# Will this change to a Trainium2 kernel pass its check?

The kernel runs 3 model parts in a row (gptneo, difft, gpt2xl) on the 8 cores of one Trainium2 chip. It is written with Tile and Bass and kept as a source tree under src/, which a build step joins into one file. The check builds it, runs it in the instruction-level simulator with the race detector on, and compares the outputs with a reference. The source before the change passes.

## The change

~~~diff
--- a/src/difft/enter.py
+++ b/src/difft/enter.py
@@ -4,16 +4,17 @@
 from src.common.world import ACT, ALU, AX
 from src.difft.config import CHUNKS, CUT, EPS, HEAD_GAIN, KT, PIECES, WIDTH
 from src.difft.plan import P
-def constants(k):
+def load(k):
     nc, a, ins = k.nc, k.arena, k.ins
     consts.averager(k, "d_mean", WIDTH)
     for n in ("cos", "sin"):
         nc.gpsimd.dma_start(out=a.new(f"d_{n}")[:], in_=ins[P + n][:, :].rearrange("(j p) e -> p j e", p=128))
-    gh, ghb = a.new("d_gh"), a.new("d_ghb")
-    nc.gpsimd.dma_start(out=ghb[:], in_=ins[P + "g_h"][:].partition_broadcast(128))
-    nc.vector.tensor_scalar(out=gh[:], in0=ghb[:], scalar1=HEAD_GAIN, scalar2=None, op0=ALU.mult)
-    lam, x, c = a.new("d_lam"), a.new("d_lamx"), a.new("d_cut")
-    nc.gpsimd.dma_start(out=lam[:].rearrange("p a e -> p (a e)"), in_=ins[P + "lam"][:, :].flatten().partition_broadcast(128))
+    nc.gpsimd.dma_start(out=a.new("d_ghb")[:], in_=ins[P + "g_h"][:].partition_broadcast(128))
+    nc.gpsimd.dma_start(out=a.new("d_lam")[:].rearrange("p a e -> p (a e)"), in_=ins[P + "lam"][:, :].flatten().partition_broadcast(128))
+def constants(k):
+    nc, a = k.nc, k.arena
+    nc.vector.tensor_scalar(out=a.new("d_gh")[:], in0=a.get("d_ghb")[:], scalar1=HEAD_GAIN, scalar2=None, op0=ALU.mult)
+    lam, x, c = a.get("d_lam"), a.new("d_lamx"), a.new("d_cut")
     pairs = lam[:].rearrange("p (a b) e -> p a b e", b=2)
     nc.vector.tensor_tensor(out=x[:], in0=pairs[:, :, 0, :], in1=pairs[:, :, 1, :], op=ALU.mult)
     nc.vector.tensor_reduce(out=c[:, 0:2], in_=x[:], axis=AX.X, op=ALU.add)
--- a/src/difft/plan.py
+++ b/src/difft/plan.py
@@ -7,15 +7,15 @@
 def every(stage):
     return tuple(f"d{s}.{stage}" for s in CHUNKS)
 TILES = {
-    "d_mean": ([128, 128], F32, "d.const", every("mid")),
+    "d_mean": ([128, 128], F32, "d.load", every("mid")),
     "d_gh": ([128, DV], F32, "d.const", every("attn")),
-    "d_ghb": ([128, DV], BF16, "d.const", "d.const"),
-    "d_lam": ([128, 4, DQ], BF16, "d.const", "d.const"),
+    "d_ghb": ([128, DV], BF16, "d.load", "d.const"),
+    "d_lam": ([128, 4, DQ], BF16, "d.load", "d.const"),
     "d_lamx": ([128, 2, DQ], F32, "d.const", "d.const"),
     "d_cut": ([128, 4], F32, "d.const", every("attn")),
-    "d_cos": ([128, 4, 48], BF16, "d.const", every("qkv")),
-    "d_sin": ([128, 4, 48], BF16, "d.const", every("qkv")),
-    "d_h": ([128, KT, 128], BF16, "dA.qkv", every("qkv"), 2),
+    "d_cos": ([128, 4, 48], BF16, "d.load", every("qkv")),
+    "d_sin": ([128, 4, 48], BF16, "d.load", every("qkv")),
+    "d_h": ([128, KT, 128], BF16, "dA.qkv", every("qkv")),
     "d_rope": ([128, 2, 384], F32, "dA.qkv", every("qkv")),
     "d_qk": ([128, 2 * PAIR, DQ], BF16, "dA.qkv", every("qkv"), 2),
     "d_qT": ([DQ, PAIR, 512], BF16, "dA.qkv", every("attn")),
--- a/src/gptneo/config.py
+++ b/src/gptneo/config.py
@@ -7,6 +7,6 @@
 CHUNKS = {"A": A, "B": B}
 PARTS = {"A": A.part("gA", 0, 2), "B": B.part("gB", 2, 2), "C": B.part("gC", 4, 1)}
 PIECES = 2
-NORM_PIECES = 1
+NORM_PIECES = 2
 WHOLE = {"A": "gA", "B": "gB", "C": "gB"}
 
--- a/src/gptneo/mlp.py
+++ b/src/gptneo/mlp.py
@@ -3,17 +3,20 @@
 from src.common.spread import gathered
 from src.common.world import ACT, F32
 from src.gptneo.config import KT, MT, NORM_PIECES, PARTS, PIECES, WHOLE
+AHEAD = 2
 def up(k, chunk):
     nc, a, n = k.nc, k.arena, chunk.name
     hid, w, b = a.new(f"{n}_hid"), k.w["g_wup"], k.vec["gptneo_b_up"]
     x = gathered(k, n, KT, NORM_PIECES)
-    for m in range(MT):
-        out = a.bank("mm", [128, 8, chunk.own], F32)
+    for m0 in range(0, MT, AHEAD):
+        ms = range(m0, m0 + AHEAD)
+        outs = [a.bank("mm", [128, 8, chunk.own], F32) for _ in ms]
         for lo, hi in ((0, KT // 2), (KT // 2, KT)):
-            chain(nc, out, [(w(kt)[:, m * 128 : (m + 1) * 128], x(kt)) for kt in range(lo, hi)], lo == 0, hi == KT)
-            if hi == KT:
-                nc.scalar.activation(out=hid[:, m, :, :], in_=out, func=ACT.Gelu_apprx_tanh, bias=b[:, m : m + 1], scale=1.0)
-            yield
+            for m, out in zip(ms, outs):
+                chain(nc, out, [(w(kt)[:, m * 128 : (m + 1) * 128], x(kt)) for kt in range(lo, hi)], lo == 0, hi == KT)
+                if hi == KT:
+                    nc.scalar.activation(out=hid[:, m, :, :], in_=out, func=ACT.Gelu_apprx_tanh, bias=b[:, m : m + 1], scale=1.0)
+                yield
 def down(k, part):
     a = k.arena
     chunk, own = PARTS[part]
--- a/src/gptneo/norm.py
+++ b/src/gptneo/norm.py
@@ -18,7 +18,7 @@
 def standard(k, chunk):
     for j in chunk.range:
         xn = k.arena.new(f"g_xn{j}")
-        on = "a" if j == chunk.range[-1] else "v"
+        on = "v" if j == chunk.first else "a"
         standardize(k, k.arena.get(f"g_x{j}")[:], xn[:], 128, WIDTH, EPS, on, xn[:])
         yield
 def run(k, chunk):
--- a/src/order.py
+++ b/src/order.py
@@ -1,10 +1,11 @@
 START = """
 +g_x01 +g_gb +g_wq +g_wk +g_wv +g_x234 +g_xown
+d.load
 gA.stat gA.norm
-gA.qkv*2 gA.attn*1 gB.stat*1 gA.qkv*1 gA.attn*1 gA.qkv*1 gB.stat*1 gA.qkv*2 gB.stat
+gA.qkv*2 gA.attn*1 gB.stat*1 gA.qkv*1 gA.attn*1 gB.stat*1 gA.qkv*1 gA.attn*1 gA.qkv*2 gB.stat
 +g_wo +g_wup
-vec.turn gA.attn*2 gB.norm*5 gA.attn*1 gB.norm*5 gA.attn gB.norm
-g.own
+vec.turn gA.attn*1 gB.norm*5 gA.attn*1 gB.norm*5 gA.attn gB.norm
+g.own d.const
 gA.wo
 """
 REST = """
@@ -12,23 +13,23 @@
 gB.qkv*2 gB.attn*1 gB.qkv*1 gA.mid*2 gB.attn*1 gB.qkv*1 gA.mid gB.qkv
 gB.attn*2 gA.up*2 gB.attn*1 gA.up*2 gB.attn*1 gA.up*2 gB.attn*1 gA.up*2 gB.attn
 +d_wqkv +d_wo +d_wgu
-gB.wo d.const
-gA.up*6 gB.mid*1 gA.up gB.mid*1 gA.down*1 gB.mid gA.down
+gB.wo
+gA.up*6 gB.mid*1 gA.up gB.mid*1 gA.down*1 gB.mid gA.down*1
++d_wdown
+gA.down
 gB.up*4 gA.fin*2 gB.up*2 gA.fin*1 gB.up*6 dA.qkv*1 gB.up*2 dA.qkv gB.up
-+d_wdown
-dA.attn*1 gB.down*1 gA.fin*1 dA.attn*1 gB.down*1
-+x_k
-gA.fin dA.attn*1 gB.down*1 dA.attn gB.down*1 dA.wo gB.down
++x_k +x_wqkv
+dA.attn*1 gB.down*1 gA.fin*1 dA.attn*1 gB.down*1 gA.fin dA.attn*1 gB.down*1 dA.attn gB.down*1 dA.wo gB.down
 gC.down*2 dA.mid*1 gC.down*1 dA.mid gC.down
-+x_wqkv
-gB.fin*2 x.cache*2 gB.fin*1 dA.up*2 gC.fin*2 dA.up gC.fin*1 dA.down
-x.cache*3 dB.qkv*2 dA.fin*1 dB.attn*1 dB.qkv dA.fin dB.attn*1 dC.qkv*1 dB.attn*1 dC.qkv gB.fin
-+x_wo x.bias
+gB.fin*2 x.cache*3 gB.fin*1 x.cache*4 dA.up*2 gC.fin*2 dA.up gC.fin*1 dA.down
++x_wo
+dB.qkv*2 dA.fin*1 dB.attn*1 dB.qkv dA.fin dB.attn*1 dC.qkv*1 dB.attn*1 dC.qkv gB.fin
+x.bias
 dC.attn*1 dB.attn*1 gC.fin x.qkv*1 dC.attn*1 dB.attn dC.attn*1
 +x_v
-dB.wo x.qkv dC.attn x.cache
+dB.wo x.qkv dC.attn
+dC.wo x.cache
 +x_wup
-dC.wo
 x.attn*2 dB.mid*1 x.attn*1 dB.mid x.attn*2 dC.mid*1 x.attn*1
 +x_wdown
 dC.mid x.attn
@@ -37,9 +38,8 @@
 dB.down
 x.up
 dC.down
-dB.fin
 x.down
-dC.fin
+dB.fin*1 dC.fin dB.fin
 x.fin
 """
 TEXTS = (START, REST)
--- a/src/stages.py
+++ b/src/stages.py
@@ -99,6 +99,8 @@
         head, what = name.split(".")
         if head == "vec":
             return once(lambda: (k.vec.turn(0), k.vec.turn(1)))
+        if name == "d.load":
+            return once(lambda: d_enter.load(k))
         if name == "d.const":
             return once(lambda: d_enter.constants(k))
         if head == "x":
~~~

## Review

The change adds a stage d.load after the first line of loads, makes d_h single-buffered, splits the norm exchange in two and reorders many stages. Which files make up src/?

~~~text
$ wc -l src/*
    1 src/NAME
  206 src/build.py
   86 src/common/arena.py
    1 src/common/bass_.py
   57 src/common/colnorm.py
   23 src/common/consts.py
   24 src/common/ctx.py
   19 src/common/exchange.py
   23 src/common/order.py
   31 src/common/partial.py
    9 src/common/pipeline.py
   28 src/common/rownorm.py
   19 src/common/rows.py
   17 src/common/rsqrt.py
   10 src/common/softmax.py
   23 src/common/spread.py
   75 src/common/stream.py
   14 src/common/total.py
   27 src/common/vectors.py
   35 src/common/world.py
   48 src/difft/attention.py
    8 src/difft/config.py
   30 src/difft/enter.py
   12 src/difft/finish.py
   23 src/difft/mlp.py
   54 src/difft/plan.py
   17 src/difft/proj.py
   41 src/difft/qkv.py
   76 src/gpt2xl/attention.py
   44 src/gpt2xl/cache.py
    8 src/gpt2xl/config.py
   40 src/gpt2xl/enter.py
   60 src/gpt2xl/mlp.py
   15 src/gpt2xl/norm.py
   57 src/gpt2xl/plan.py
   33 src/gptneo/attention.py
   11 src/gptneo/config.py
   14 src/gptneo/finish.py
   21 src/gptneo/mlp.py
   49 src/gptneo/norm.py
   51 src/gptneo/plan.py
   17 src/gptneo/proj.py
   17 src/gptneo/qkv.py
    8 src/main.py
   45 src/order.py
   45 src/schedule.py
  108 src/stages.py
 1680 total
~~~

The listing shows 1680 lines over 47 files; the stage order sits in src/order.py. Which mm banks and which program order does src/schedule.py give the stages?

~~~text
$ cat -n src/schedule.py | sed -n '1,45p'
1	from contextlib import ExitStack
2	from src import order, stages
3	from src.common import colnorm, consts, rownorm, rsqrt, vectors
4	from src.common.arena import Arena
5	from src.common.ctx import Ctx
6	from src.common.order import finished, parse, play
7	from src.common.stream import Stream
8	from src.common.vectors import Vectors
9	from src.common.world import ENGINES
10	from src.difft import enter as d_enter
11	from src.difft import plan as d_plan
12	from src.gpt2xl import enter as x_enter
13	from src.gpt2xl import plan as x_plan
14	from src.gptneo import plan as g_plan
15	BANKS = {"mm": (0, 3, 1), "at": (3, 3, 1), "tp": (6, 2, 1)}
16	ORDERED = ({ENGINES.PE, ENGINES.Activation, ENGINES.DVE, ENGINES.SP}, {ENGINES.PE})
17	def tables():
18	    return [consts.TILES, rownorm.TILES, colnorm.TILES, rsqrt.TILES, vectors.TILES, g_plan.TILES, d_plan.TILES, x_plan.TILES]
19	def constants(k):
20	    ins = k.ins
21	    consts.identity(k, "ident")
22	    consts.masks(k)
23	    k.vec = Vectors(k)
24	    named = lambda layer, names: {layer + n: ins[layer + n] for n in names}
25	    k.vec.load(0, named(g_plan.P, g_plan.VECTORS) | named(d_plan.P, d_plan.VECTORS))
26	    k.vec.load(1, named(x_plan.P, x_plan.VECTORS))
27	    consts.averager(k, "g_mean", 2048)
28	def run(tc, ins, outs):
29	    parts = [parse(t) for t in order.TEXTS]
30	    places = sum(parts, [])
31	    arena = Arena(tc, places, tables(), BANKS)
32	    k = Ctx(tc, ins, outs, arena)
33	    with ExitStack() as stack:
34	        arena.open(stack)
35	        stream = Stream(k)
36	        k.w = stream.weights
37	        for loads in (g_plan.loads, d_plan.loads, x_plan.loads):
38	            loads(stream, ins)
39	        with tc.nc.named_scope("start"):
40	            constants(k)
41	        live, stage = {}, stages.make(k, stream)
42	        for part, engines in zip(parts, ORDERED):
43	            with tc.manual_schedule(engines=engines):
44	                play(k, part, stage, live)
45	        finished(live)
~~~

The change drops d_h to one buffer. Where does src/difft/qkv.py write and read d_h, and could one generator hold two tiles of it at once?

~~~text
$ cat -n src/difft/qkv.py | sed -n '1,41p'
1	from src.common.ctx import chain
2	from src.common.pipeline import rounds
3	from src.common.world import ALU, BF16, F32
4	from src.difft.config import CHUNKS, DQ, DV, KT, PAIR, PIECES, SCALE
5	def rotate(k, qk, ps, j):
6	    nc, a = k.nc, k.arena
7	    r = a.new("d_rope")
8	    halves = ps.rearrange("p (s e) -> p s e", e=48)
9	    for i, table in enumerate(("d_cos", "d_sin")):
10	        t = a.get(table)[:, j, :].unsqueeze(1).to_broadcast([128, 8, 48])
11	        nc.vector.tensor_tensor(out=r[:, i, :].rearrange("p (s e) -> p s e", e=48), in0=halves, in1=t, op=ALU.mult)
12	    v = r[:].rearrange("p i (s h e) -> p i s h e", h=2, e=48)
13	    out = qk[:].rearrange("p s (h e) -> p s h e", h=2)
14	    nc.vector.tensor_tensor(out=out[:, :, 0, :], in0=v[:, 0, :, 0, :], in1=v[:, 1, :, 1, :], op=ALU.subtract)
15	    nc.vector.tensor_tensor(out=out[:, :, 1, :], in0=v[:, 0, :, 1, :], in1=v[:, 1, :, 0, :], op=ALU.add)
16	def run(k, letter):
17	    nc, a, chunk = k.nc, k.arena, CHUNKS[letter]
18	    w, qT, kT, v = (k.w["d_wqkv"], *(a.get(x) for x in ("d_qT", "d_kT", "d_v")))
19	    pieces = PIECES[letter]
20	    per = KT // pieces
21	    def project(j):
22	        h = a.new("d_h")
23	        for i in range(pieces):
24	            every = a.get(f"{chunk.name}1_all{i}")[:].rearrange("p r m (j t) -> p j m r t", j=chunk.blocks)
25	            k.evac(h[:, i * per : (i + 1) * per, :].rearrange("p m (r t) -> p m r t", r=8), every[:, j - chunk.first], on="va"[i])
26	        ps, pv = a.bank("mm", [128, 2 * PAIR * DQ], F32), a.bank("mm", [128, DV], F32)
27	        chain(nc, ps, [(h[:, kt, :], w(kt)[:, : 2 * PAIR * DQ]) for kt in range(KT)])
28	        chain(nc, pv, [(h[:, kt, :], w(kt)[:, 2 * PAIR * DQ :]) for kt in range(KT)])
29	        k.evac(v[:, j, :], pv, on="a")
30	        qk = a.new("d_qk")
31	        rotate(k, qk, ps, j)
32	        return (qk,)
33	    def turn(j, qk):
34	        blk = slice(j * 128, (j + 1) * 128)
35	        pt = a.bank("tp", [DQ, 2 * PAIR, 128], BF16)
36	        for s in range(2 * PAIR):
37	            nc.tensor.transpose(pt[:, s, :], qk[:, s, :], a.get("ident")[:])
38	        k.evac(qT[:, :, blk], pt[:, :PAIR, :], scale=SCALE, on="v")
39	        k.evac(kT[:, :, blk], pt[:, PAIR:, :], on="a")
40	        return ()
41	    yield from rounds([(j,) for j in chunk.range], project, turn)
~~~

src/schedule.py line 15 gives group mm three banks, and line 16 keeps PE, Activation, DVE and SP in program order in the first part, only PE in the second. How does src/common/order.py count partial steps?

~~~text
$ cat -n src/common/order.py | sed -n '1,23p'
1	def parse(text):
2	    out = []
3	    for line in text.strip().split("\n"):
4	        for word in line.split("#")[0].split():
5	            stage, _, n = word.partition("*")
6	            out.append((stage, int(n) if n else None))
7	    return out
8	def play(k, order, stages, live):
9	    for stage, n in order:
10	        with k.nc.named_scope(stage.lstrip("+")):
11	            if stage not in live:
12	                live[stage] = stages(stage)
13	            count = 0
14	            while n is None or count < n:
15	                try:
16	                    next(live[stage])
17	                except StopIteration:
18	                    live[stage] = None
19	                    break
20	                count += 1
21	def finished(live):
22	    for stage, g in live.items():
23	        assert g is None or next(g, "done") == "done", f"order: {stage} is not finished"
~~~

src/difft/qkv.py line 41 drives project and turn through rounds. In which step does src/common/pipeline.py call project for each block?

~~~text
$ cat -n src/common/pipeline.py | sed -n '1,9p'
1	def rounds(items, *steps):
2	    items = list(items)
3	    state = {}
4	    for n in range(len(items) + len(steps) - 1):
5	        for i, step in enumerate(steps):
6	            if 0 <= n - i < len(items):
7	                item = items[n - i]
8	                state[item] = step(*item, *state.get(item, ()))
9	        yield
~~~

The change keeps two mm banks open across the yields of up, while src/difft/qkv.py line 26 takes two in one step and src/schedule.py line 15 gives three. The steps of gB.up depend on MT, the number of hidden tiles. Which values do MT, KT and the chunks have in src/gptneo/config.py?

~~~text
$ cat -n src/gptneo/config.py | sed -n '1,11p'
1	from src.common.world import Chunk
2	WIDTH, KT = 2048, 16
3	HEADS, DH = 2, 128
4	HIDDEN, MT = 1024, 8
5	EPS, SCALE = 1e-05, 0.0884
6	A, B = Chunk("gA", 0, 2), Chunk("gB", 2, 3)
7	CHUNKS = {"A": A, "B": B}
8	PARTS = {"A": A.part("gA", 0, 2), "B": B.part("gB", 2, 2), "C": B.part("gC", 4, 1)}
9	PIECES = 2
10	NORM_PIECES = 1
11	WHOLE = {"A": "gA", "B": "gB", "C": "gB"}
~~~

NORM_PIECES moves from 1 to 2. Where does src/gptneo/proj.py pass the pieces on?

~~~text
$ cat -n src/gptneo/proj.py | sed -n '1,17p'
1	from src.common import partial, total
2	from src.common.colnorm import ColNorm
3	from src.common.spread import Spread
4	from src.common.world import ALU
5	from src.gptneo.config import EPS, HEADS, KT, NORM_PIECES, PIECES
6	def run(k, chunk):
7	    a, n = k.arena, chunk.name
8	    mixT = a.get(f"{n}_mixT")
9	    acts = [mixT[:, h].rearrange("p r j t -> p (r j t)") for h in range(HEADS)]
10	    yield from partial.run(k, chunk, k.w["g_wo"], acts, KT, f"{n}1", PIECES, "av")
11	def mid(k, chunk):
12	    nc, a, n = k.nc, k.arena, chunk.name
13	    res, x1 = a.get(f"{n}_res"), a.new(f"{n}_x1")
14	    norm = ColNorm(k, x1[:], a.get("g_mean"), EPS, k.vec["gptneo_g_m"], k.vec["gptneo_b_m"])
15	    yield from total.add_parts(k, f"{n}1", KT, PIECES, res, x1, norm.add)
16	    norm.finish(Spread(k, n, chunk, KT, NORM_PIECES))
17	    nc.vector.tensor_tensor(out=res[:], in0=x1[:], in1=k.vec["gptneo_b_down"].unsqueeze(1).to_broadcast(list(res.shape)), op=ALU.add)
~~~

src/gptneo/config.py gives MT 8, so up has 16 steps in pairs of four, and no line of src/order.py leaves a pair open at dA.qkv*1. The order now runs a third gA.attn step before the last two gA.qkv steps. What does each step of src/gptneo/attention.py read?

~~~text
$ cat -n src/gptneo/attention.py | sed -n '1,33p'
1	from src.common.ctx import chain
2	from src.common.pipeline import rounds
3	from src.common.softmax import softmax_rows
4	from src.common.world import BF16, F32
5	from src.gptneo.config import DH, HEADS
6	def run(k, chunk):
7	    nc, a = k.nc, k.arena
8	    qT, kT, v, ident = (a.get(n) for n in ("g_qT", "g_kT", "g_v", "ident"))
9	    mixT = a.new(f"{chunk.name}_mixT")
10	    def scores(h, i):
11	        lo = max(0, i - 2)
12	        nk = i - lo + 1
13	        s = a.bank("at", [128, nk * 128], F32)
14	        nc.tensor.matmul(s, lhsT=qT[:, h, i * 128 : (i + 1) * 128], rhs=kT[:, h, lo * 128 : (i + 1) * 128], start=True, stop=False)
15	        if i >= 2:
16	            nc.tensor.matmul(s[:, :128], lhsT=ident[:], rhs=a.get("mask_far")[:], start=False, stop=False)
17	        nc.tensor.matmul(s[:, (nk - 1) * 128 :], lhsT=ident[:], rhs=a.get("mask_causal")[:], start=False, stop=True)
18	        p = a.new("g_p")[:, : nk * 128]
19	        softmax_rows(k, s, p, a.new("g_stat"))
20	        return lo, nk, p
21	    def turn(h, i, lo, nk, p):
22	        ps = a.bank("tp", [128, nk * 128], BF16)
23	        for b in range(nk):
24	            nc.tensor.transpose(ps[:, b * 128 : (b + 1) * 128], p[:, b * 128 : (b + 1) * 128], ident[:])
25	        pT = a.new("g_pT")[:, : nk * 128]
26	        k.evac(pT, ps, on="va"[h])
27	        return lo, nk, pT
28	    def mix(h, i, lo, nk, pT):
29	        m = a.bank("at", [128, 128], F32)
30	        chain(nc, m, [(v[:, lo + b, h * DH : (h + 1) * DH], pT[:, b * 128 : (b + 1) * 128]) for b in range(nk)])
31	        k.evac(mixT[:, h, :, i - chunk.first, :], m.rearrange("p (r t) -> p r t", r=8), on="a")
32	        return ()
33	    yield from rounds([(h, i) for h in range(HEADS) for i in chunk.range], scores, turn, mix)
~~~

The pair of gB.up is complete after 4 and after 12 steps, so dA.qkv*1 finds no open pair; gA.fin and gB.mid do. In which step does src/gptneo/qkv.py write the queries, keys and values that attention reads?

~~~text
$ cat -n src/gptneo/qkv.py | sed -n '1,17p'
1	from src.common.ctx import chain
2	from src.common.world import F32
3	from src.gptneo.config import DH, HEADS, KT, SCALE
4	def run(k, chunk):
5	    nc, a = k.nc, k.arena
6	    hT = a.get("g_hT")
7	    for h in range(HEADS):
8	        for w, out, scale, on in (("g_wq", "g_qT", SCALE, "v"), ("g_wk", "g_kT", None, "a")):
9	            ps = a.bank("mm", [128, chunk.tokens], F32)
10	            chain(nc, ps, [(k.w[w](kt)[:, h * DH : (h + 1) * DH], hT[:, kt, chunk.span]) for kt in range(KT)])
11	            k.evac(a.get(out)[:, h, chunk.span], ps, scale=scale, on=on)
12	            yield
13	        for j in chunk.range if h == 0 else ():
14	            ps = a.bank("mm", [128, HEADS * DH], F32)
15	            chain(nc, ps, [(hT[:, kt, j * 128 : (j + 1) * 128], k.w["g_wv"](kt)) for kt in range(KT)])
16	            k.evac(a.get("g_v")[:, j, :], ps, on="a")
17	            yield
~~~

src/gptneo/qkv.py writes g_qT and g_kT of head 1 in steps 5 and 6; rounds makes gA.attn's third step score (1, 0), which the new order runs after step 4. gA.fin*1 and gB.mid*1 run while a pair of up holds two of three mm banks. How many mm banks does one step of src/common/total.py take before its yield?

~~~text
$ cat -n src/common/total.py | sed -n '1,14p'
1	from src.common.ctx import chain
2	from src.common.world import ALU, F32
3	def add_parts(k, name, tiles, pieces, res, out, then=None):
4	    nc, a = k.nc, k.arena
5	    own, per = out.shape[1], tiles // pieces
6	    for piece in range(pieces):
7	        got = a.get(f"{name}_got{piece}")
8	        ps = a.bank("mm", [128, per, own], F32)
9	        chain(nc, ps.rearrange("p m t -> p (m t)"), [(a.get("ident")[:], got[:, r, :]) for r in range(8)])
10	        ms = slice(piece * per, (piece + 1) * per)
11	        nc.vector.tensor_tensor(out=out[:, :, ms], in0=ps.rearrange("p m t -> p t m"), in1=res[:, :, ms], op=ALU.add)
12	        if then:
13	            then(ms)
14	        yield
~~~

src/common/total.py takes one mm bank per step; gA.fin*1 falls while gB.up holds two. Does src/gptneo/finish.py take more mm banks or add steps around add_parts?

~~~text
$ cat -n src/gptneo/finish.py | sed -n '1,14p'
1	from src.common import rows, total
2	from src.gptneo.config import KT, PARTS, PIECES, WHOLE
3	def run(k, part, enter):
4	    a = k.arena
5	    chunk, own = PARTS[part]
6	    n = chunk.name
7	    y = a.new(f"{n}_y")
8	    entry = enter()
9	    yield from total.add_parts(k, f"{n}2", KT, PIECES, a.get(f"{WHOLE[part]}_res")[:, own, :], y, entry.add)
10	    entry.finish()
11	    yield
12	    r = a.new(f"{n}_rows")
13	    yield from rows.to_rows(k, y[:], r[:], KT)
14	    rows.to_output(k, chunk, r[:], k.outs[0], n)
~~~

src/gptneo/finish.py runs add_parts in its first two steps, with one mm bank each; its third step, the gA.fin*1 beside gB.up's open pair, is entry.finish(). At gA.attn's third step four of six gA.qkv steps have run, and head 1 of g_qT and g_kT is written in steps 5 and 6. Does the changed kernel stop at that early read?

## Verdict

1. The change moves loads and constants, halves d_h, splits the norm gather, opens pairs of mm banks, and runs gA.attn's third step after four gA.qkv steps.
2. src/gptneo/qkv.py lines 7 to 17: for two blocks, steps 1 and 2 write head 0 of g_qT and g_kT, 3 and 4 write g_v, 5 and 6 write head 1.
3. src/common/pipeline.py lines 4 to 8 and line 33 of src/gptneo/attention.py: the third step calls scores(1, 0), whose line 14 reads head 1 of both tiles.
4. The old order ran all six steps first. Now the matmul precedes both writes, and src/schedule.py line 16 keeps PE in program order; a later write cannot serve it. The bytes are unwritten or another tensor's.
5. Banks: pairs of up hold two of three. src/common/total.py line 8 takes one per step of add_parts, as in gB.mid*1; the gA.fin*1 beside an open pair comes after add_parts; dA.qkv*1 comes after twelve steps, with no pair open.
6. d_h: one project uses one tile, and its matmuls stay in PE order; the wait for reuse was not read.
7. The early read weighs most: bad read.

Forecast: bad read.

## The check

~~~text
tile_stack_gptneo_difft_gpt2xl.py: 45 modules, 1526 lines
E   concourse.bass_interp.WorkerFailure: Worker process crashed during simulation: 1 (exit code 1), 2 (exit code 1), 3 (exit code 1), 4 (exit code 1), 5 (exit code 1), 6 (exit code 1), 7 (exit code 1), 8 (exit code 1)
E   Worker 1 raised RuntimeError: Attempt to read data for sbuf tensor g_qT_355 (id: 46) accessed memory that's potentially conflicting with
E     - g_xn1_250 (debug: Some(OpDebugInfo(OpDebugInfoData { op_name: None, tensorizer_id: None, filename: Some("tile_stack_gptneo_difft_gpt2xl.py"), lineno: Some(111), bass_funcname: Some("common_arena__Arena.new"), kernel_name: Some("test_tile_stack_gptneo_difft_gpt2xl:timed_kernel/gA.stat"), 
E    [len(self.mem_ids) = 387]
E   caused by RuntimeError: in instruction I-5917: OpDebugInfo(OpDebugInfoData { op_name: None, tensorizer_id: None, filename: Some("tile_stack_gptneo_difft_gpt2xl.py"), lineno: Some(1161), bass_funcname: Some("gptneo_attention__run.<locals>.scores"), kernel_name: Some("test_tile_stack_gptneo_difft_gpt2xl:timed_kernel/gA.attn"), 
E   (The other workers' errors are in this exception's `raised`, and on stderr.)
1 failed
~~~

## Finding the cause

The run answered that the kernel stops at the early read: scores reads g_qT where g_xn1 lies. The printed lines of src/gptneo/qkv.py, src/gptneo/attention.py and src/common/pipeline.py place the cause in one line of src/order.py. Does the kernel pass once the last two gA.qkv steps precede the third gA.attn step?

Worker 1 reads g_qT in scores of src/gptneo/attention.py and finds bytes of g_xn1. Rounds in src/common/pipeline.py makes gA.attn's third step call scores(1, 0), and line 14 there reads head 1 of g_qT and g_kT. src/gptneo/qkv.py writes head 1 in steps 5 and 6, after head 0 (steps 1 and 2) and the values (steps 3 and 4). The changed fourth line of START in src/order.py runs 2 + 1 + 1 = 4 gA.qkv steps, then the third gA.attn step, and then gA.qkv*2. The matmul is thus issued before the writes of head 1, and the bytes still belong to g_xn1. The old order had all six steps before it.

~~~diff
--- a/src/order.py
+++ b/src/order.py
@@ -2,7 +2,7 @@
 +g_x01 +g_gb +g_wq +g_wk +g_wv +g_x234 +g_xown
 d.load
 gA.stat gA.norm
-gA.qkv*2 gA.attn*1 gB.stat*1 gA.qkv*1 gA.attn*1 gB.stat*1 gA.qkv*1 gA.attn*1 gA.qkv*2 gB.stat
+gA.qkv*2 gA.attn*1 gB.stat*1 gA.qkv*1 gA.attn*1 gB.stat*1 gA.qkv*3 gA.attn*1 gB.stat
 +g_wo +g_wup
 vec.turn gA.attn*1 gB.norm*5 gA.attn*1 gB.norm*5 gA.attn gB.norm
 g.own d.const
~~~

The read of g_qT finds head 1 written, so this message should go away and the kernel likely passes. The third gA.attn step still runs ahead of the last gB.stat step and vec.turn, so the earlier start mostly stays.

~~~text
tile_stack_gptneo_difft_gpt2xl.py: 45 modules, 1526 lines
Relative error of output 0 in the simulator: 4.204e-03
Relative error of output 1 in the simulator: 5.961e-03
Relative error of output 2 in the simulator: 7.247e-03
1 passed
~~~

## Why

The changed order in src/order.py ran gA.attn's third step after four gA.qkv steps. For chunk A, src/gptneo/qkv.py writes head 0 of g_qT and g_kT in steps 1 and 2, g_v in steps 3 and 4, and head 1 in steps 5 and 6. Through rounds in src/common/pipeline.py, the third attention step calls scores(1, 0), which reads head 1 of both tiles. Worker 1 stopped in scores, reading g_qT where bytes of g_xn1 lay. The patch changed one line of src/order.py, so that all six gA.qkv steps precede the third gA.attn step, and the check passed with the rest of the change in place. In these runs, scoring head 1 after four gA.qkv steps failed, and scoring it after all six, as the source before the change also did, held.

Read before the verdict: src/schedule.py:1-45, src/difft/qkv.py:1-41, src/common/order.py:1-23, src/common/pipeline.py:1-9, src/gptneo/config.py:1-11, src/gptneo/proj.py:1-17, src/gptneo/attention.py:1-33, src/gptneo/qkv.py:1-17, src/common/total.py:1-14, src/gptneo/finish.py:1-14.
